# Will this change to a Trainium2 kernel pass its check?

The kernel runs 3 model parts in a row (beit, dsv2, gptneo) on the 8 cores of one Trainium2 chip. It is written with Tile and Bass and kept as a source tree under src/, which a build step joins into one file. The check builds it, runs it in the instruction-level simulator with the race detector on, and compares the outputs with a reference. The source before the change passes.

## The change

~~~diff
--- a/src/beit/attention.py
+++ b/src/beit/attention.py
@@ -4,7 +4,7 @@
 from src.common.gemm import chain
 from src.common.rows import evacuate
 from src.common.section import Section
-from src.common.types import ALU, BF
+from src.common.types import ALU, BF, CORES
 def load_bias(k, b):
     table = k.ins["beit_pos_bias"]
     for h in range(HEADS):
@@ -48,30 +48,42 @@
         h, i = units[u]
         dst = pT[h][:, :, i * 128:(i + 1) * 128]
         done["e", u] = s.on(engine, [turns[u % 2], pT[h]], lambda: evacuate(getattr(nc, engine), dst, turns[u % 2][:], nc), tickets(("T", u)))
-    def product(h):
-        last = [("e", h * TILES + i) for i in range(TILES)]
-        done["O", h] = s.pe([outs[h], b.v, pT[h]], lambda: chain(nc, outs[h][:], [(b.v[:, r, h, :], pT[h][:, r, :]) for r in range(TILES)]), tickets(*last))
-    def divide(h):
+    def product(u):
+        h, i = units[u]
+        cols = slice(i * 128, (i + 1) * 128)
+        done["O", u] = s.pe([outs[h], b.v, pT[h]], lambda: chain(nc, outs[h][:, cols], [(b.v[:, r, h, :], pT[h][:, r, cols]) for r in range(TILES)]), tickets(("e", u)))
+    def divide(h, first, last):
         mine, sums = slice(h * HEAD, (h + 1) * HEAD), slice((1 - h) * HEAD, (2 - h) * HEAD)
-        inverse = softmax.invert(k, s, total[mine, :], total, outs[h][sums, :], outs[h], tickets(("O", h)))
-        for cols, n, at in ((slice(0, FRONT), OWN_FRONT, 0), (slice(FRONT, None), OWN - OWN_FRONT, OWN_FRONT)):
-            view = lambda t, cols=cols, n=n: t[mine, cols].rearrange("p (s i) -> p s i", i=n)
-            s.dve([outs[h], total, b.mix], lambda v=view, a=at, c=n: nc.vector.tensor_tensor(b.mix[mine, :, a:a + c], v(outs[h]), v(total), ALU.mult), [inverse])
-    for step in ((score, 0), (score, 1), (score, 2), (bias, 0), (exp, 0), (bias, 1), (exp, 1), (score, 3), (bias, 2)):
-        step[0](step[1])
+        cols = slice(first * 128, last * 128)
+        inverse = softmax.invert(k, s, total[mine, cols], total, outs[h][sums, cols], outs[h], tickets(("O", h * TILES + last - 1)))
+        if first == 0:
+            move(h, mine, slice(0, FRONT), OWN_FRONT, slice(0, OWN_FRONT), slice(0, CORES), inverse)
+        for lo, hi in pieces(first, last):
+            n = OWN - OWN_FRONT
+            move(h, mine, slice(FRONT + lo * n, FRONT + hi * n), n, slice(OWN_FRONT, OWN), slice(lo, hi), inverse)
+    def move(h, mine, cols, n, at, cores, inverse):
+        view = lambda t: t[mine, cols].rearrange("p (s i) -> p s i", i=n)
+        s.dve([outs[h], total, b.mix], lambda: nc.vector.tensor_tensor(b.mix[mine, cores, at], view(outs[h]), view(total), ALU.mult), [inverse])
+    for u in range(3):
+        score(u)
+        bias(u)
+        exp(u)
+    score(3)
     for u in range(len(units)):
         turn(u)
         if u + 4 < len(units):
             score(u + 4)
-        if u + 2 < len(units):
-            exp(u + 2)
         if u + 3 < len(units):
             bias(u + 3)
-        out(u, "vector" if u % 2 else "scalar")
-        if u == TILES:
-            product(0)
-            divide(0)
-    product(1)
-    divide(1)
+            exp(u + 3)
+        if u > 0:
+            product(u - 1)
+        out(u, "scalar" if u in (3, 6) else "vector")
+    product(len(units) - 1)
+    divide(0, 0, TILES)
+    divide(1, 0, TILES)
     s.run()
+def pieces(first, last):
+    n = OWN - OWN_FRONT
+    return [(-(-(max(first * 128, FRONT) - FRONT) // n), (last * 128 - FRONT) // n)]
 
--- a/src/beit/plan.py
+++ b/src/beit/plan.py
@@ -21,7 +21,7 @@
         self.x = [sb("act", 2 * KB * i, [P, J * P], BF, f"x{i}") for i in range(TILES)]
         self.hn = [sb("act", 8 * KB + 2 * KB * i, [P, J * P], BF, f"hn{i}") for i in range(TILES)]
         self.hT = sb("act", 16 * KB, [P, J, T], BF, "hT")
-        self.xo = sb("act", 41 * KB, [OWN, J * P], BF, "xo")
+        self.xo = sb("w_moe", 50 * KB, [OWN, J * P], BF, "xo")
         self.xoT = sb("act", 47 * KB, [P, J, OWN], F32, "xoT")
     def heads(self):
         sb = self.sb
--- a/src/beit/prologue.py
+++ b/src/beit/prologue.py
@@ -1,5 +1,7 @@
 import concourse.bass as bass
+from src.beit import weights
 from src.beit.config import EPS, FRONT, J, OWN, OWN_FRONT, TILES
+from src.common.gemm import idle
 from src.common.norms import row_stats, rsqrt
 from src.common.rows import evacuate
 from src.common.types import ALU, BF, F32
@@ -10,28 +12,41 @@
     x, eng, rest = k.ins["beit_x"], k.nc.gpsimd, OWN - OWN_FRONT
     eng.dma_start(b.xo[0:OWN_FRONT, :], x[bass.ds(me * OWN_FRONT, OWN_FRONT), :])
     eng.dma_start(b.xo[OWN_FRONT:OWN, :], x[bass.ds(me * rest + FRONT, rest), :])
-def norm(k, b):
+def run(k, b):
+    bank = k.arena.ps("stat", [128, 512])
+    idle(k, bank, b.x[0][:, 0:512], 12)
+    weights.bias(k, b)
+    mv = k.arena.small("mv", [128, TILES, 2], F32)
+    rstd = k.arena.small("rstd1", [128, TILES], F32)
+    def stats(i):
+        row_stats(k, b.x[i], mv[:, i, :], k.arena.small("stats", [128, 2, 6], F32, bufs=2))
+    def scale(i):
+        rsqrt(k, rstd[:, i:i + 2], mv[:, i:i + 2, 1], EPS)
+    def apply(i):
+        k.nc.vector.tensor_scalar(b.hn[i][:], b.x[i][:], mv[:, i, 0:1], rstd[:, i:i + 1], ALU.subtract, ALU.mult)
+    stats(0)
+    stats(1)
+    scale(0)
+    stats(2)
+    apply(0)
+    apply(1)
+    stats(3)
+    scale(2)
+    weights.add_bias(k, b)
+    apply(2)
+    apply(3)
+    weights.gains(k, b)
+    for i in range(TILES):
+        turn(k, b, i)
+        if i == 1:
+            idle(k, bank, b.hn[0][:, 0:512], 4)
+def turn(k, b, i):
     nc = k.nc
-    for pair in range(TILES // 2):
-        mv = k.arena.small("mv", [128, 2, 2], F32, bufs=2)
-        rstd = k.arena.small("rstd1", [128, 2], F32, bufs=2)
-        for i in range(2):
-            stats = k.arena.small("stats", [128, 2, 6], F32, bufs=2)
-            row_stats(k, b.x[2 * pair + i], mv[:, i, :], stats)
-        rsqrt(k, rstd[:], mv[:, :, 1], EPS)
-        for i in range(2):
-            n = 2 * pair + i
-            normed = nc.vector.tensor_scalar(b.hn[n][:], b.x[n][:], mv[:, i, 0:1], rstd[:, i:i + 1], ALU.subtract, ALU.mult)
-    k.order.mark("beit rows", normed)
-def turn(k, b):
-    nc, ident = k.nc, k.consts.ident
-    for i in range(TILES):
-        ps = k.arena.ps("tr", [128, J, 128], BF)
-        cols = b.hn[i][:].rearrange("t (p j) -> t j p", j=J)
-        for j in range(J):
-            nc.tensor.transpose(ps[:, j, :], cols[:, j, :], ident[:])
-        out = b.hT[:, :, i * 128:(i + 1) * 128]
-        evacuate(nc.scalar if i % 2 else nc.vector, out, ps[:], nc)
+    ps = k.arena.ps("tr", [128, J, 128], BF)
+    cols = b.hn[i][:].rearrange("t (p j) -> t j p", j=J)
+    for j in range(J):
+        nc.tensor.transpose(ps[:, j, :], cols[:, j, :], k.consts.ident[:])
+    evacuate(nc.scalar if i % 2 else nc.vector, b.hT[:, :, i * 128:(i + 1) * 128], ps[:], nc)
 def turn_own(k, b):
     nc, ident = k.nc, k.consts.ident
     ps = k.arena.ps("tr", [128, J, OWN], BF)
--- a/src/beit/weights.py
+++ b/src/beit/weights.py
@@ -24,16 +24,17 @@
         (b.wup, [(b.wup[:], i["beit_w_up"][:, :].rearrange("(p j) n -> p j n", j=J))]),
         (b.wdown, [(b.wdown[:], i["beit_w_down"][:, :].rearrange("(p m) n -> p m n", m=M))]),
     ])
-def fold(k, b):
+def bias(k, b):
+    bias = vec(b, "b_a")
+    b.bias_ps, b.row_ps = k.arena.ps("mix", [128, 2]), k.arena.ps("gemm", [1, 128])
+    for w in range(2):
+        chain(k.nc, b.bias_ps[:, w:w + 1], [(b.wqkv[:, w, j, :], bias[:, j:j + 1]) for j in range(J)])
+    chain(k.nc, b.row_ps[:], [(bias[:, j:j + 1], b.wqkv[:, 2, j, :]) for j in range(J)])
+def add_bias(k, b):
+    k.nc.vector.tensor_tensor(b.beff[:, 0:2], b.bias_ps[:], b.cols[:, 0:2], ALU.add)
+    k.nc.vector.tensor_tensor(b.v_row[:], b.row_ps[:], b.bv_row[:], ALU.add)
+def gains(k, b):
     nc = k.nc
-    ps = k.arena.ps("stat", [128, 2])
-    row = k.arena.ps("mix", [1, 128])
-    bias = vec(b, "b_a")
-    for w in range(2):
-        chain(nc, ps[:, w:w + 1], [(b.wqkv[:, w, j, :], bias[:, j:j + 1]) for j in range(J)])
-    chain(nc, row[:], [(bias[:, j:j + 1], b.wqkv[:, 2, j, :]) for j in range(J)])
-    nc.vector.tensor_tensor(b.beff[:, 0:2], ps[:], b.cols[:, 0:2], ALU.add)
-    nc.vector.tensor_tensor(b.v_row[:], row[:], b.bv_row[:], ALU.add)
     nc.scalar.copy(b.gain[:], vec(b, "g_a"))
     slices = b.wqkv[:].rearrange("p w j n -> p j w n")
     fold_gain(k, nc.scalar, slices[:, 0:J // 2], b.gain[:, 0:J // 2], J // 2)
--- a/src/common/gemm.py
+++ b/src/common/gemm.py
@@ -4,12 +4,12 @@
         inst = nc.tensor.matmul(out, lhsT, rhs, start=first and i == 0, stop=last and i == end)
     return inst
 def warm(k, section, bank, rhs, tile, count):
-    def emit():
-        for _ in range(count):
-            inst = k.nc.tensor.matmul(bank[:, 0:rhs.shape[1]], k.consts.ident[:], rhs, start=True, stop=True)
-        return inst
     if count:
-        section.pe([bank, tile, k.consts.ident], emit)
+        section.pe([bank, tile, k.consts.ident], lambda: idle(k, bank, rhs, count))
+def idle(k, bank, rhs, count):
+    for _ in range(count):
+        inst = k.nc.tensor.matmul(bank[:, 0:rhs.shape[1]], k.consts.ident[:], rhs, start=True, stop=True)
+    return inst
 def fold_ranks(nc, out, ident, slots):
     chain(nc, out, [(ident, s) for s in slots])
 
--- a/src/dsv2/close.py
+++ b/src/dsv2/close.py
@@ -1,7 +1,7 @@
-from src.dsv2.config import J, OWN, T
+from src.dsv2.config import J, OWN
 from src.common.gemm import fold_ranks
 from src.common.rows import to_rows
-from src.common.types import ALU, BF, CORES
+from src.common.types import ALU, CORES
 def reduce(k, d, h):
     nc = k.nc
     js = slice(h * J, (h + 1) * J)
@@ -10,9 +10,9 @@
     nc.vector.tensor_tensor(d.y1T[h][:], ps[:], d.x3[:, js, :], ALU.add)
 def rows(k, d, h):
     to_rows(k, d.y1n[h], d.y1T[h], "tr", [k.nc.vector, k.nc.scalar])
-def landing(k, h):
-    return k.nc.dram_tensor(f"y1_rows{h}", [T, J * 128], BF)
-def store(k, d, h, box, rows):
-    box.gather(d.y1n[h][:], "R t d -> S (R t) d")
-    k.nc.sync.dma_start(k.outs[1][:, h * J * 128:(h + 1) * J * 128], rows[:, :])
+def send(d, h, box):
+    box.gather(d.y1n[h][:], "R t d -> S t R d")
+def store(k, d, h):
+    cols = slice(h * J * 128, (h + 1) * J * 128)
+    k.nc.sync.dma_start(k.outs[1][:, cols].rearrange("(r t) d -> t r d", t=OWN), d.rowsR[h][:])
 
--- a/src/dsv2/plan.py
+++ b/src/dsv2/plan.py
@@ -12,9 +12,9 @@
         self.sin = self.small("sinT", [P, T], BF)
         self.own_cos = sb("w_eff", 15 * KB, [P, OWN], BF, "own_cos")
         self.own_sin = sb("w_eff", 15 * KB + 128, [P, OWN], BF, "own_sin")
-        self.staged = sb("w_moe", 0, [P, 2, TILES + 1, 32], BF, "staged")
+        self.staged = sb("w_moe", 44 * KB, [P, 2, TILES + 1, 32], BF, "staged")
     def natural(self):
-        return self.sb("w_moe", KB, [P, 2, P], BF, "natural", bufs=4)
+        return self.sb("w_moe", 45 * KB, [P, 2, P], BF, "natural", bufs=4)
     def raw(self):
         sb = self.sb
         self.wq_raw = sb("w_raw", 0, [P, HALVES, J, HEADS * QDIM], BF, "wq_raw")
@@ -95,4 +95,5 @@
         sb = self.sb
         self.y1T = [sb("act", 27 * KB + 768 * h, [P, J, OWN], BF, f"y1T{h}") for h in range(HALVES)]
         self.y1n = [sb("act", 2 * KB * h, [OWN, J * P], BF, f"y1n{h}") for h in range(HALVES)]
+        self.rowsR = [sb("w_moe", 16 * KB * (h + 1), [OWN, CORES, J * P], BF, f"rowsR{h}") for h in range(HALVES)]
 
--- a/src/schedule.py
+++ b/src/schedule.py
@@ -35,7 +35,7 @@
         begin(k, b, d, g)
         beit(k, b, d)
         dsv2(k, d, b, g)
-        gptneo(k, g, d)
+        tail(k, d, g)
 def begin(k, b, d, g):
     b.weights()
     b.entry()
@@ -60,25 +60,23 @@
     dsv2_weights.second(k, d)
 def beit(k, b, d):
     with k.exchange.open(b.mixR[:]) as (mix,):
-        beit_prologue.turn_own(k, b)
-        beit_merge.prepare(k, b)
-        beit_prologue.norm(k, b)
-        beit_prologue.turn(k, b)
-        beit_weights.fold(k, b)
+        beit_prologue.run(k, b)
         beit_qkv.run(k, b)
         dsv2_fold.natural(k, d)
         beit_attention.run(k, b)
         beit_merge.send(b, mix)
     b.middle()
     with k.exchange.open(*(t[:] for t in b.h2R)) as h2:
+        beit_prologue.turn_own(k, b)
+        beit_merge.prepare(k, b)
         beit_weights.fold_up(k, b)
-        dsv2_fold.tables(k, d)
         beit_merge.run(k, b)
         beit_ffn.norm(k, b, h2)
     beit_close.prepare(k, b)
     b.ffn()
     with k.exchange.open(*(t[:] for t in b.partR)) as part:
         dsv2_weights.gate(k, d, after="beit h1")
+        dsv2_fold.tables(k, d)
         dsv2_fold.weights(k, d)
         beit_ffn.up(k, b)
         beit_ffn.down(k, b, part)
@@ -107,9 +105,6 @@
         dsv2_merge.reduce(k, d)
         dsv2_moe_norm.run(k, d, h3)
     behind_moe(k, d, b, g)
-    with k.exchange.open(*(t[:] for t in (*d.lastR, *d.part7R))) as boxes:
-        dsv2_moe_up.run(k, d)
-        dsv2_moe_down.run(k, d, boxes[:2], boxes[2:])
 def behind_moe(k, d, b, g):
     d.down_weights()
     g.weights()
@@ -123,26 +118,29 @@
     with k.exchange.open(d.xlR[:], rows[:, :, :]) as (xl, y0):
         dsv2_moe_norm.share_last(k, d, xl)
         beit_close.store(k, b, y0, rows)
-def gptneo(k, g, d):
-    gptneo_keys.turn(k, g)
+def tail(k, d, g):
     d.close()
     g.entry()
     g.heads()
     g.close()
-    rows = [dsv2_close.landing(k, h) for h in range(2)]
-    with k.exchange.open(*(r[:, :] for r in rows), g.partR[:]) as (y1a, y1b, y2):
+    with k.exchange.open(*(t[:] for t in (*d.lastR, *d.part7R, *d.rowsR, g.partR))) as (l0, l1, p0, p1, y1a, y1b, y2):
+        dsv2_moe_up.run(k, d)
+        dsv2_moe_down.run(k, d, (l0, l1), (p0, p1))
+        gptneo_keys.turn(k, g)
         dsv2_close.reduce(k, d, 0)
         dsv2_close.rows(k, d, 0)
-        dsv2_close.store(k, d, 0, y1a, rows[0])
+        dsv2_close.send(d, 0, y1a)
         gptneo_enter.run(k, g, d.lastR, d.xlR[:, 7])
+        dsv2_close.store(k, d, 0)
         gptneo_close.prepare(k, g)
         gptneo_qkv.run(k, g)
-        dsv2_close.reduce(k, d, 1)
         gptneo_attention.scores(k, g)
         gptneo_attention.soft(k, g)
+        dsv2_close.reduce(k, d, 1)
         gptneo_attention.mix(k, g)
         gptneo_close.project(k, g, y2)
         dsv2_close.rows(k, d, 1)
-        dsv2_close.store(k, d, 1, y1b, rows[1])
+        dsv2_close.send(d, 1, y1b)
         gptneo_close.store(k, g)
+        dsv2_close.store(k, d, 1)
 
~~~

## Review

The change moves xo from region act at 41 KB to region w_moe at 50 KB, and moves staged and natural in src/dsv2/plan.py inside the same region. This read of src/beit/plan.py asks which tiles the beit plan places, at which offsets and with which sizes, and whether another one lies in w_moe.

~~~text
$ cat -n src/beit/plan.py | sed -n '1,75p'
1	from src.beit.config import HEADS, HID, J, M, OWN, T, TILES
2	from src.common.types import BF, CORES, F32, P
3	KB = 1024
4	class Plan:
5	    def __init__(self, k):
6	        self.sb, self.small = k.arena.sb, k.arena.small
7	    def weights(self):
8	        sb = self.sb
9	        self.wqkv = sb("w_a", 0, [P, 3, J, P], BF, "wqkv")
10	        self.wo = sb("w_a", 6 * KB, [P, CORES, J * P], BF, "wo")
11	        self.wup = sb("w_a", 22 * KB, [P, J, HID], BF, "wup")
12	        self.wdown = sb("w_a", 30 * KB, [P, M, J * P], BF, "wdown")
13	        self.vecs = self.small("vecs", [P, 8, J], BF)
14	        self.cols = self.small("cols", [P, 3 + M], BF)
15	        self.beff = self.small("beff", [P, 3 + M], F32)
16	        self.bv_row = self.small("bv_row", [1, P], BF)
17	        self.v_row = self.small("v_row", [1, P], BF)
18	        self.gain = self.small("gain", [P, J], F32)
19	    def entry(self):
20	        sb = self.sb
21	        self.x = [sb("act", 2 * KB * i, [P, J * P], BF, f"x{i}") for i in range(TILES)]
22	        self.hn = [sb("act", 8 * KB + 2 * KB * i, [P, J * P], BF, f"hn{i}") for i in range(TILES)]
23	        self.hT = sb("act", 16 * KB, [P, J, T], BF, "hT")
24	        self.xo = sb("act", 41 * KB, [OWN, J * P], BF, "xo")
25	        self.xoT = sb("act", 47 * KB, [P, J, OWN], F32, "xoT")
26	    def heads(self):
27	        sb = self.sb
28	        self.qT = sb("act", 24 * KB, [P, T], BF, "qT")
29	        self.kT = sb("act", 25 * KB, [P, T], BF, "kT")
30	        self.v = sb("act", 33 * KB + 512, [P, TILES, HEADS, P], BF, "v")
31	        self.bias = sb("act", 27 * KB, [P, HEADS, 896], BF, "bias")
32	        self.raw_bias = sb("act", 37 * KB, [P, HEADS, 896], BF, "raw_bias")
33	        self.mix = sb("act", 45 * KB, [P, CORES, OWN], BF, "mix")
34	        self.mixR = sb("act", 46 * KB, [P, CORES, OWN], BF, "mixR")
35	    def score(self):
36	        sb = self.sb
37	        s = [sb("act", (16 + 2 * i) * KB, [P, T], F32, f"s{i}") for i in range(3)]
38	        p = [sb("act", 30 * KB + 512 + KB * i, [P, T], BF, f"p{i}") for i in range(3)]
39	        sums = sb("act", 22 * KB, [P, T], F32, "sums")
40	        return s, p, self.small("low", [P, HEADS * TILES], F32), sums
41	    def turned(self):
42	        return [self.sb("act", (37 + 4 * h) * KB, [P, TILES, T], BF, f"pT{h}") for h in range(HEADS)]
43	    def middle(self):
44	        sb = self.sb
45	        self.x1 = sb("act", 28 * KB, [P, J, OWN], F32, "x1")
46	        self.c = sb("act", 30 * KB, [P, J, OWN], F32, "c")
47	        self.sq = sb("act", 32 * KB, [P, J, OWN], BF, "sq")
48	        self.x1b = sb("act", 33 * KB, [P, J, OWN], BF, "x1b")
49	        self.rstd = sb("act", 49 * KB, [P, OWN], F32, "rstd")
50	        self.h2 = [sb("act", 34 * KB + 512 * i, [P, J // 2, OWN], BF, f"h2{i}") for i in range(2)]
51	        self.h2R = [sb("act", 4 * KB * i, [P, CORES, J // 2, OWN], BF, f"h2R{i}") for i in range(2)]
52	    def ffn(self):
53	        sb = self.sb
54	        self.hid = sb("act", 8 * KB, [P, M, T], BF, "hid")
55	        half = J // 2
56	        self.part = [sb("act", (12 + 4 * i) * KB, [P, CORES, half, OWN], BF, f"part{i}") for i in range(2)]
57	        self.partR = [sb("act", (20 + 4 * i) * KB, [P, CORES, half * OWN], BF, f"partR{i}") for i in range(2)]
58	    def close(self):
59	        sb = self.sb
60	        self.y0T = sb("act", 35 * KB, [P, J, OWN], BF, "y0T")
61	        self.y0n = sb("act", 36 * KB, [OWN, J * P], BF, "y0n")
~~~

The lines showed xo placed by line 24 at act 41 KB, where line 42 also puts pT[1], and no line of 1 to 61 placing anything in w_moe. This read of src/dsv2/plan.py asks which tiles lie in w_moe beside xo at 50 KB, staged at 44 KB, natural at 45 KB and rowsR at 16 KB and 32 KB.

~~~text
$ cat -n src/dsv2/plan.py | sed -n '1,80p'
1	from src.dsv2.config import EXPERT, HALVES, HEADS, HTILES, J, L, LAST, N, NOPE, OWN, QDIM, SHARED, T, TILES, VDIM
2	from src.common.types import BF, CORES, F32, P
3	KB = 1024
4	class Plan:
5	    def __init__(self, k):
6	        self.sb, self.small = k.arena.sb, k.arena.small
7	    def tables(self):
8	        sb = self.sb
9	        self.gains = self.small("gains", [P, 2, HALVES, J], BF)
10	        self.g_c = self.small("g_c", [P, L], BF)
11	        self.cos = self.small("cosT", [P, T], BF)
12	        self.sin = self.small("sinT", [P, T], BF)
13	        self.own_cos = sb("w_eff", 15 * KB, [P, OWN], BF, "own_cos")
14	        self.own_sin = sb("w_eff", 15 * KB + 128, [P, OWN], BF, "own_sin")
15	        self.staged = sb("w_moe", 0, [P, 2, TILES + 1, 32], BF, "staged")
16	    def natural(self):
17	        return self.sb("w_moe", KB, [P, 2, P], BF, "natural", bufs=4)
18	    def raw(self):
19	        sb = self.sb
20	        self.wq_raw = sb("w_raw", 0, [P, HALVES, J, HEADS * QDIM], BF, "wq_raw")
21	        self.wkv_raw = sb("w_raw", 12 * KB, [P, HALVES, J, L * P + 64], BF, "wkv_raw")
22	    def attention_weights(self):
23	        sb = self.sb
24	        self.wq = sb("w_eff", 0, [P, J, HEADS * QDIM], BF, "wq")
25	        self.wkv = sb("w_eff", 6 * KB, [P, J, L * P + 64], BF, "wkv")
26	        self.wlift = sb("w_att", 0, [P, L, HEADS * (NOPE + VDIM)], BF, "wlift")
27	        self.wo2 = sb("w_att", 4 * KB, [P, HEADS, N * P], BF, "wo2")
28	    def moe_weights(self):
29	        sb = self.sb
30	        self.wg = sb("w_moe", 0, [P, HALVES, J, EXPERT], BF, "wg")
31	        self.wu = sb("w_moe", 22 * KB, [P, HALVES, J, EXPERT], BF, "wu")
32	        self.wsg = sb("w_moe", 44 * KB, [P, HALVES, J, SHARED], BF, "wsg")
33	        self.wsu = sb("w_moe", 49 * KB + 512, [P, HALVES, J, SHARED], BF, "wsu")
34	    def down_weights(self):
35	        self.wd = self.sb("w_raw", 0, [P, HTILES, N * P], BF, "wd")
36	    def entry(self):
37	        sb = self.sb
38	        self.sq2 = sb("act", 24 * KB, [P, J, OWN], BF, "sq2")
39	        self.rstd2 = sb("act", 26 * KB, [P, OWN], F32, "rstd2")
40	        self.n = sb("act", 0, [P, J, OWN], BF, "n")
41	        self.nR = sb("act", KB, [P, CORES, J, OWN], BF, "nR")
42	    def latents(self):
43	        sb = self.sb
44	        self.lsq = sb("act", 26 * KB + 256, [P, L, OWN], BF, "lsq")
45	        self.lrstd = sb("act", 27 * KB + 256, [P, OWN], F32, "lrstd")
46	        self.lt = sb("act", 27 * KB + 512, [P, L, OWN], F32, "lt")
47	        self.kr = sb("act", 28 * KB + 512, [64, OWN], BF, "kr")
48	        self.krt = sb("act", 28 * KB + 640, [P, 2, OWN], F32, "krt")
49	        self.kv = sb("act", 7 * KB, [P, L + 1, OWN], BF, "kv")
50	        self.kvR = sb("act", 7 * KB + 512, [P, CORES, L + 1, OWN], BF, "kvR")
51	        self.kvC = sb("act", 12 * KB, [P, L + 1, T], BF, "kvC")
52	    def heads(self):
53	        sb = self.sb
54	        self.q = sb("act", 16 * KB, [P, HEADS, T], BF, "q")
55	        self.qr = sb("act", 17 * KB + 512, [P, T], BF, "qr")
56	        self.qrot = sb("act", 18 * KB + 256, [P, T], BF, "qrot")
57	        self.qt = sb("act", 28 * KB, [P, 2, T], F32, "qt")
58	        self.kn = sb("act", 20 * KB, [P, HEADS, T], BF, "kn")
59	        self.v2 = sb("act", 21 * KB + 512, [P, TILES, HEADS * VDIM], BF, "v2")
60	        self.total = sb("act", 33 * KB + 512, [P, T], F32, "total2")
61	        self.mix2 = sb("act", 32 * KB, [P, HEADS, T], BF, "mix2")
62	    def probs(self):
63	        return [self.sb("act", 24 * KB + 768 * i, [P, T], BF, f"p2{i}") for i in range(3)]
64	    def turned(self):
65	        return [self.sb("act", 27 * KB + 2304 * h, [P, TILES, T], BF, f"pT2{h}") for h in range(HEADS)]
66	    def merge(self):
67	        sb = self.sb
68	        self.part5 = [sb("act", 6 * KB * h, [P, CORES, J, OWN], BF, f"part5{h}") for h in range(HALVES)]
69	        self.part5R = [sb("act", (38 + 6 * h) * KB, [P, CORES, J * OWN], BF, f"part5R{h}") for h in range(HALVES)]
70	        self.x3 = sb("act", 24 * KB, [P, N, OWN], F32, "x3")
71	        self.sq3 = sb("act", 27 * KB, [P, N, OWN], BF, "sq3")
72	        self.xg = sb("act", 28 * KB + 512, [P, N, OWN], F32, "xg")
73	        self.h3 = [sb("act", 33 * KB + 512 + 768 * h, [P, J, OWN], BF, f"h3{h}") for h in range(HALVES)]
74	        self.h3R = [sb("act", (12 + 6 * h) * KB, [P, CORES, J, OWN], BF, f"h3R{h}") for h in range(HALVES)]
75	        self.rstd3 = sb("act", 10 * KB + 768, [P, OWN], F32, "rstd3")
76	    def moe(self):
77	        sb = self.sb
78	        self.hid2 = sb("act", 0, [P, HTILES, T], BF, "hid2")
79	        self.part7 = [sb("act", (38 + 6 * h) * KB, [P, CORES, J, OWN], BF, f"part7{h}") for h in range(HALVES)]
80	        self.part7R = [sb("act", (12 + 6 * h) * KB, [P, CORES, J * OWN], BF, f"part7R{h}") for h in range(HALVES)]
~~~

The lines showed wg at 0, wu at 22 KB, wsg at 44 KB and wsu at 49.5 KB in w_moe. Open hazards: rowsR over wg and wu, xo, staged and natural over wsg and wsu, peer writes into rowsR before readers end. This read of src/schedule.py asks at what point of the program each tile is placed and each exchange opened.

~~~text
$ cat -n src/schedule.py | sed -n '28,107p'
28	from src.gptneo import qkv as gptneo_qkv
29	from src.gptneo import weights as gptneo_weights
30	from src.gptneo.plan import Plan as GptneoPlan
31	ORDERED = {mybir.EngineType.PE, mybir.EngineType.Activation, mybir.EngineType.DVE, mybir.EngineType.Pool}
32	def run(tc, ins, outs):
33	    with Machine(tc, ins, outs) as k, tc.manual_schedule(engines=ORDERED):
34	        b, d, g = BeitPlan(k), Dsv2Plan(k), GptneoPlan(k)
35	        begin(k, b, d, g)
36	        beit(k, b, d)
37	        dsv2(k, d, b, g)
38	        gptneo(k, g, d)
39	def begin(k, b, d, g):
40	    b.weights()
41	    b.entry()
42	    beit_prologue.load(k, b)
43	    beit_weights.vectors(k, b)
44	    beit_weights.first(k, b)
45	    b.heads()
46	    beit_attention.load_bias(k, b)
47	    k.consts.build()
48	    me = k.nc.gpsimd.partition_id()
49	    beit_prologue.load_own(k, b, me)
50	    beit_qkv.ones(k, b)
51	    beit_weights.second(k, b)
52	    d.tables()
53	    d.raw()
54	    d.attention_weights()
55	    d.moe_weights()
56	    g.vectors()
57	    dsv2_weights.vectors(k, d, me)
58	    gptneo_weights.vectors(k, g)
59	    dsv2_weights.first(k, d)
60	    dsv2_weights.second(k, d)
61	def beit(k, b, d):
62	    with k.exchange.open(b.mixR[:]) as (mix,):
63	        beit_prologue.turn_own(k, b)
64	        beit_merge.prepare(k, b)
65	        beit_prologue.norm(k, b)
66	        beit_prologue.turn(k, b)
67	        beit_weights.fold(k, b)
68	        beit_qkv.run(k, b)
69	        dsv2_fold.natural(k, d)
70	        beit_attention.run(k, b)
71	        beit_merge.send(b, mix)
72	    b.middle()
73	    with k.exchange.open(*(t[:] for t in b.h2R)) as h2:
74	        beit_weights.fold_up(k, b)
75	        dsv2_fold.tables(k, d)
76	        beit_merge.run(k, b)
77	        beit_ffn.norm(k, b, h2)
78	    beit_close.prepare(k, b)
79	    b.ffn()
80	    with k.exchange.open(*(t[:] for t in b.partR)) as part:
81	        dsv2_weights.gate(k, d, after="beit h1")
82	        dsv2_fold.weights(k, d)
83	        beit_ffn.up(k, b)
84	        beit_ffn.down(k, b, part)
85	    b.close()
86	def dsv2(k, d, b, g):
87	    d.entry()
88	    d.latents()
89	    with k.exchange.open(d.nR[:], d.kvR[:]) as (n, kv):
90	        beit_close.reduce(k, b)
91	        dsv2_enter.run(k, d, b.y0T, n)
92	        dsv2_latent.run(k, d, kv)
93	    d.heads()
94	    d.merge()
95	    with k.exchange.open(*(t[:] for t in d.part5R)) as part:
96	        beit_close.rows(k, b)
97	        dsv2_query.run(k, d)
98	        dsv2_latent.unpack(k, d)
99	        dsv2_lift.run(k, d)
100	        dsv2_weights.up(k, d, after="dsv2 lifted")
101	        dsv2_attention.run(k, d)
102	        dsv2_merge.project(k, d, part)
103	    with k.exchange.open(*(t[:] for t in d.h3R)) as h3:
104	        d.moe()
105	        d.gates()
106	        dsv2_moe_up.spread_gates(k, d)
107	        dsv2_merge.reduce(k, d)
~~~

The lines showed moe_weights placed at line 55 before tables and natural are used, gate at line 81 after mark beit h1, and up at line 100 after mark dsv2 lifted. The change deletes the mark beit rows. This grep over src asks who sets and who awaits each order mark, and which lines name staged, natural or the four moe weights.

~~~text
$ grep -rnE '\.mark\(|after|class Order|\.staged|natural\(|d\.w(g|u|sg|su)\b|\.xo\b|\.natural' src
src/gptneo/weights.py:6:def keys(k, g, after):
src/gptneo/weights.py:7:    k.stream.load([(g.k_past, [(g.k_past[:], k.ins["gptneo_k_past"][:, :, :, :].rearrange("b h s e -> s (b h) e"))])], after)
src/gptneo/weights.py:8:def main(k, g, after):
src/gptneo/weights.py:18:    ], after)
src/schedule.py:69:        dsv2_fold.natural(k, d)
src/schedule.py:81:        dsv2_weights.gate(k, d, after="beit h1")
src/schedule.py:100:        dsv2_weights.up(k, d, after="dsv2 lifted")
src/schedule.py:119:    dsv2_weights.down(k, d, after="dsv2 h1")
src/schedule.py:120:    gptneo_weights.keys(k, g, after="dsv2 h1")
src/schedule.py:121:    gptneo_weights.main(k, g, after="dsv2 h1")
src/common/section.py:7:    def pe(self, tiles, fn, after=()):
src/common/section.py:8:        return self._add("tensor", tiles, fn, after)
src/common/section.py:9:    def act(self, tiles, fn, after=()):
src/common/section.py:10:        return self._add("scalar", tiles, fn, after)
src/common/section.py:11:    def dve(self, tiles, fn, after=()):
src/common/section.py:12:        return self._add("vector", tiles, fn, after)
src/common/section.py:13:    def on(self, engine, tiles, fn, after=()):
src/common/section.py:14:        return self._add(engine, tiles, fn, after)
src/common/section.py:17:    def _add(self, engine, tiles, fn, after):
src/common/section.py:22:        self.ops.append((engine, fn, tuple(after)))
src/common/section.py:32:            for engine, fn, after in self.ops:
src/common/section.py:33:                if after is None:
src/common/section.py:36:                for other, n in after:
src/common/section.py:48:        full = s.pe([bank, *reads], lambda c=chain, p=bank: c(p), after=[free[b]] if free[b] else [])
src/common/section.py:49:        free[b] = s.on(engine, [bank, *tiles], lambda e=evacuate, p=bank: e(p), after=[full])
src/common/stream.py:6:    def load(self, loads, after=None):
src/common/stream.py:14:            if after:
src/common/stream.py:15:                self.k.order.wait(section, after)
src/common/order.py:3:class Order:
src/common/order.py:11:        return self.tc.issue_after(self.marks[name].ins)
src/common/exchange.py:14:            self.k.order.mark(mark, wait)
src/common/softmax.py:13:def invert(k, section, out, out_tile, sums, sums_tile, after):
src/common/softmax.py:14:    a = section.act([sums_tile, out_tile], lambda: k.nc.scalar.activation(out, sums, ACT.Ln), after)
src/beit/prologue.py:11:    eng.dma_start(b.xo[0:OWN_FRONT, :], x[bass.ds(me * OWN_FRONT, OWN_FRONT), :])
src/beit/prologue.py:12:    eng.dma_start(b.xo[OWN_FRONT:OWN, :], x[bass.ds(me * rest + FRONT, rest), :])
src/beit/prologue.py:25:    k.order.mark("beit rows", normed)
src/beit/prologue.py:38:    cols = b.xo[:].rearrange("t (p j) -> t j p", j=J)
src/beit/merge.py:22:    k.order.mark("beit merged", x1)
src/beit/plan.py:24:        self.xo = sb("act", 41 * KB, [OWN, J * P], BF, "xo")
src/dsv2/moe_up.py:30:        expert, shared = ((d.wg, d.wsg), (d.wu, d.wsu))[which]
(59 lines in all)
~~~

The 40 lines printed, of 59, showed mark beit rows set at src/beit/prologue.py:25, issue_after at src/common/order.py:11 and, of src/dsv2, moe_up.py:30 with the four moe weights; none of them names beit rows as a mark to wait for. This grep of src/dsv2 asks who names staged, natural, wg, wu, wsg, wsu or a mark, and whether one of these lines waits on beit rows.

~~~text
$ grep -rnE 'order\.|staged|natural|\.w(g|u|sg|su)\b|beit rows|stream\.|def (gate|up|first|second|vectors|tables|weights)|sync\.|gpsimd\.' src/dsv2
src/dsv2/moe_down.py:25:        k.nc.gpsimd.tensor_copy(d.lastp[h][:], d.part7[h][:, CORES - 1, :, OWN - LAST:])
src/dsv2/moe_up.py:9:    nc.sync.dma_start(d.grow[:], k.ins["dsv2_gates"][:, :].rearrange("t x -> x t"))
src/dsv2/moe_up.py:13:    nc.gpsimd.memset(d.gM[:], 1.0)
src/dsv2/moe_up.py:14:    nc.gpsimd.tensor_copy(d.gM[0:MIXED[0], :], d.gB[0:MIXED[0], :])
src/dsv2/moe_up.py:30:        expert, shared = ((d.wg, d.wsg), (d.wu, d.wsu))[which]
src/dsv2/close.py:17:    k.nc.sync.dma_start(k.outs[1][:, h * J * 128:(h + 1) * J * 128], rows[:, :])
src/dsv2/plan.py:7:    def tables(self):
src/dsv2/plan.py:15:        self.staged = sb("w_moe", 0, [P, 2, TILES + 1, 32], BF, "staged")
src/dsv2/plan.py:16:    def natural(self):
src/dsv2/plan.py:17:        return self.sb("w_moe", KB, [P, 2, P], BF, "natural", bufs=4)
src/dsv2/plan.py:30:        self.wg = sb("w_moe", 0, [P, HALVES, J, EXPERT], BF, "wg")
src/dsv2/plan.py:31:        self.wu = sb("w_moe", 22 * KB, [P, HALVES, J, EXPERT], BF, "wu")
src/dsv2/plan.py:32:        self.wsg = sb("w_moe", 44 * KB, [P, HALVES, J, SHARED], BF, "wsg")
src/dsv2/plan.py:33:        self.wsu = sb("w_moe", 49 * KB + 512, [P, HALVES, J, SHARED], BF, "wsu")
src/dsv2/plan.py:83:    def gates(self):
src/dsv2/fold.py:3:def weights(k, d):
src/dsv2/fold.py:17:def natural(k, d):
src/dsv2/fold.py:22:        nat = d.natural()
src/dsv2/fold.py:24:        c, s = d.staged[0:rows, 0, i, :], d.staged[0:rows, 1, i, :]
src/dsv2/fold.py:30:def tables(k, d):
src/dsv2/lift.py:10:        k.order.mark("dsv2 lifted", kn)
src/dsv2/weights.py:5:def vectors(k, d, me):
src/dsv2/weights.py:8:        nc.gpsimd.dma_start(d.gains[:, n], i["dsv2_" + name][:].rearrange("(h p j) -> p h j", h=HALVES, j=J))
src/dsv2/weights.py:9:    nc.gpsimd.dma_start(d.g_c[:], i["dsv2_g_c"][:].rearrange("(p l) -> p l", l=L))
src/dsv2/weights.py:12:        nc.gpsimd.dma_start(d.staged[:, n, 0:TILES, :], table[:, :].rearrange("(i p) c -> p i c", p=128))
src/dsv2/weights.py:13:        nc.gpsimd.dma_start(d.staged[0:OWN, n, TILES, :], table[bass.ds(me * OWN, OWN), :])
src/dsv2/weights.py:14:def first(k, d):
src/dsv2/weights.py:16:    k.stream.load([
src/dsv2/weights.py:20:def second(k, d, after=None):
src/dsv2/weights.py:22:    k.stream.load([
src/dsv2/weights.py:26:def gate(k, d, after):
src/dsv2/weights.py:27:    k.stream.load([(d.wg, pieces(d.wg, k.ins["dsv2_w_gate"][0]))], after)
src/dsv2/weights.py:28:def up(k, d, after):
src/dsv2/weights.py:30:    k.stream.load([
src/dsv2/weights.py:31:        (d.wu, pieces(d.wu, i["dsv2_w_up"][0])),
src/dsv2/weights.py:32:        (d.wsg, [(d.wsg[:], by_halves(i["dsv2_w_sg"][:, :]))]),
src/dsv2/weights.py:33:        (d.wsu, [(d.wsu[:], by_halves(i["dsv2_w_su"][:, :]))]),
src/dsv2/weights.py:40:    k.stream.load([(d.wd, [
src/dsv2/moe_norm.py:14:    k.nc.gpsimd.tensor_copy(d.xl[:], d.x3[:, :, OWN - LAST:])
~~~

The lines showed no waiter on beit rows in src/dsv2; gate loads wg alone and up loads wu, wsg and wsu after dsv2 lifted, so staged, natural and xo now lie under late loads. The attention pipeline is another hazard of tile reuse. This read of src/beit/attention.py asks which tickets protect each probability, score and turn tile in the new order.

~~~text
$ cat -n src/beit/attention.py | sed -n '1,78p'
1	import concourse.bass as bass
2	from src.beit.config import FRONT, HEAD, HEADS, OWN, OWN_FRONT, TILES
3	from src.common import softmax
4	from src.common.gemm import chain
5	from src.common.rows import evacuate
6	from src.common.section import Section
7	from src.common.types import ALU, BF
8	def load_bias(k, b):
9	    table = k.ins["beit_pos_bias"]
10	    for h in range(HEADS):
11	        src = table[h:h + 1, :]
12	        skewed = bass.AP(tensor=src.tensor, offset=src.offset, ap=[[1, 128], [1, 896]])
13	        k.nc.sync.dma_start(b.raw_bias[:, h, :], skewed)
14	def flip_bias(k, b):
15	    for h in range(HEADS):
16	        for half in range(2):
17	            cols = slice(448 * half, 448 * (half + 1))
18	            ps = k.arena.ps("score", [128, 448])
19	            k.nc.tensor.matmul(ps[:], k.consts.flip[:], b.raw_bias[:, h, cols], start=True, stop=True)
20	            k.nc.scalar.copy(b.bias[:, h, cols], ps[:])
21	def run(k, b):
22	    nc, s = k.nc, Section(k, "beit attention")
23	    units = [(h, i) for h in range(HEADS) for i in range(TILES)]
24	    scores = [k.arena.ps(g, [128, 512], bank=n) for g in ("score", "gemm") for n in range(2)]
25	    turns = [k.arena.ps("tr", [128, TILES, 128], BF, bank=n) for n in range(2)]
26	    outs = [k.arena.ps("mix", [128, 512], bank=0), k.arena.ps("stat", [128, 512], bank=0)]
27	    neg, p, low, total = b.score()
28	    pT = b.turned()
29	    done = {}
30	    tickets = lambda *names: [done[n] for n in names if n in done]
31	    def score(u):
32	        h, i = units[u]
33	        rows, ps = slice(h * HEAD, (h + 1) * HEAD), scores[u % 4]
34	        done["S", u] = s.pe([ps, b.qT, b.kT], lambda: nc.tensor.matmul(ps[:], b.qT[rows, i * 128:(i + 1) * 128], b.kT[rows, :], start=True, stop=True), tickets(("a", u - 4)))
35	    def bias(u):
36	        h, i = units[u]
37	        at = 384 - 128 * i
38	        done["a", u] = s.dve([scores[u % 4], b.bias, neg[u % 3], low], lambda: softmax.add_max(k, neg[u % 3][:], scores[u % 4][:], b.bias[:, h, at:at + 512], low[:, u:u + 1]), tickets(("S", u), ("x", u - 3)))
39	    def exp(u):
40	        done["x", u] = s.act([neg[u % 3], p[u % 3], low], lambda: softmax.exp_negated(k, p[u % 3][:], neg[u % 3][:], low[:, u:u + 1]), tickets(("a", u), ("T", u - 3)))
41	    def turn(u):
42	        def emit():
43	            for r in range(TILES):
44	                inst = nc.tensor.transpose(turns[u % 2][:, r, :], p[u % 3][:, r * 128:(r + 1) * 128], k.consts.ident[:])
45	            return inst
46	        done["T", u] = s.pe([turns[u % 2], p[u % 3], k.consts.ident], emit, tickets(("x", u), ("e", u - 2)))
47	    def out(u, engine):
48	        h, i = units[u]
49	        dst = pT[h][:, :, i * 128:(i + 1) * 128]
50	        done["e", u] = s.on(engine, [turns[u % 2], pT[h]], lambda: evacuate(getattr(nc, engine), dst, turns[u % 2][:], nc), tickets(("T", u)))
51	    def product(h):
52	        last = [("e", h * TILES + i) for i in range(TILES)]
53	        done["O", h] = s.pe([outs[h], b.v, pT[h]], lambda: chain(nc, outs[h][:], [(b.v[:, r, h, :], pT[h][:, r, :]) for r in range(TILES)]), tickets(*last))
54	    def divide(h):
55	        mine, sums = slice(h * HEAD, (h + 1) * HEAD), slice((1 - h) * HEAD, (2 - h) * HEAD)
56	        inverse = softmax.invert(k, s, total[mine, :], total, outs[h][sums, :], outs[h], tickets(("O", h)))
57	        for cols, n, at in ((slice(0, FRONT), OWN_FRONT, 0), (slice(FRONT, None), OWN - OWN_FRONT, OWN_FRONT)):
58	            view = lambda t, cols=cols, n=n: t[mine, cols].rearrange("p (s i) -> p s i", i=n)
59	            s.dve([outs[h], total, b.mix], lambda v=view, a=at, c=n: nc.vector.tensor_tensor(b.mix[mine, :, a:a + c], v(outs[h]), v(total), ALU.mult), [inverse])
60	    for step in ((score, 0), (score, 1), (score, 2), (bias, 0), (exp, 0), (bias, 1), (exp, 1), (score, 3), (bias, 2)):
61	        step[0](step[1])
62	    for u in range(len(units)):
63	        turn(u)
64	        if u + 4 < len(units):
65	            score(u + 4)
66	        if u + 2 < len(units):
67	            exp(u + 2)
68	        if u + 3 < len(units):
69	            bias(u + 3)
70	        out(u, "vector" if u % 2 else "scalar")
71	        if u == TILES:
72	            product(0)
73	            divide(0)
74	    product(1)
75	    divide(1)
76	    s.run()
~~~

Lines 34 to 50 answer it: turn, score, bias and exp each carry a ticket on the last user of their tile, and each such ticket is already registered in the new order. Next hazard: rowsR over wg and wu, written by peers through one merged exchange. This read of src/common/exchange.py asks what each open makes for its boxes.

~~~text
$ cat -n src/common/exchange.py | sed -n '1,80p'
1	from contextlib import contextmanager
2	GROUPS = [list(range(8))]
3	class Box:
4	    def __init__(self, k, cc, dst, landed):
5	        self.k, self.cc, self.dst, self.landed = k, cc, dst, landed
6	    def gather(self, src, pattern, mark=None):
7	        self._send(src, mark, repeat=pattern)
8	    def scatter(self, src, pattern, mark=None):
9	        self._send(src, mark, rearrange=pattern)
10	    def _send(self, src, mark, **form):
11	        inc = self.cc.remote_dma_broadcast_einops(self.dst, src, remote_sem=self.landed, **form)
12	        wait = self.cc.wait_inc(self.landed, inc, acquire=[self.dst], block_collective=mark is not None)
13	        if mark:
14	            self.k.order.mark(mark, wait)
15	class Exchange:
16	    def __init__(self, k):
17	        self.k = k
18	    @contextmanager
19	    def open(self, *dsts):
20	        with self.k.tc.collective(replica_groups=GROUPS, shared_outs=list(dsts), sems=len(dsts)) as cc:
21	            yield [Box(self.k, cc, dst, landed) for dst, landed in zip(dsts, cc.sems)]
~~~

Each open makes one collective with one semaphore per box, and the lines did not show what entry tells peers. The merged open in tail also takes in rowsR and g.partR, ahead of moe_up, moe_down and gptneo_keys.turn. This read of src/gptneo/plan.py asks which bytes g.partR, the keys and the gptneo tiles take, and whether any meet rowsR.

~~~text
$ cat -n src/gptneo/plan.py | sed -n '1,62p'
1	from src.gptneo.config import B, HALVES, HEAD, HEADS, J, N, PAIRS, PAST
2	from src.common.types import BF, CORES, F32, P
3	KB = 1024
4	class Plan:
5	    def __init__(self, k):
6	        self.sb, self.small = k.arena.sb, k.arena.small
7	    def vectors(self):
8	        self.vecs = self.small("vecs3", [P, 3, N], BF)
9	    def weights(self):
10	        sb = self.sb
11	        self.wqkv = sb("w_a", 0, [P, 3, N, HEADS * HEAD], BF, "wqkv3")
12	        self.wo = sb("w_a", 24 * KB, [P, HEADS, N * P], BF, "wo3")
13	    def keys(self):
14	        self.k_past = self.sb("w_eff", 0, [P, PAIRS, HEAD], BF, "k_past")
15	        self.keysT = self.sb("w_eff", 8 * KB, [P, PAIRS, PAST], BF, "keysT")
16	    def values(self):
17	        self.v_past = self.sb("w_att", 0, [P, PAIRS, HEAD], BF, "v_past")
18	    def entry(self):
19	        sb = self.sb
20	        self.x = sb("act", 5 * KB + 512, [P, N, B], BF, "x3b")
21	        self.x32 = sb("act", 6 * KB, [P, N, B], F32, "x32")
22	        self.c = sb("act", 7 * KB, [P, N, B], F32, "c3")
23	        self.sq = sb("act", 8 * KB, [P, N, B], BF, "sq33")
24	        self.hT = sb("act", 9 * KB, [P, N, B], BF, "hT3")
25	        self.rstd = sb("act", 9 * KB + 512, [P, B], F32, "rstd33")
26	    def heads(self):
27	        sb, at = self.sb, 9 * KB + 576
28	        self.q32 = sb("act", at, [P, HEADS, B], F32, "q32")
29	        self.q = sb("act", at + 128, [P, HEADS, B], BF, "q3")
30	        self.prod = sb("act", at + 192, [P, PAIRS], F32, "prod")
31	        self.v = sb("act", at + 320, [P, PAIRS], F32, "v3")
32	        self.sT = sb("act", at + 448, [P, PAIRS], F32, "sT")
33	        self.pT = sb("act", at + 576, [P, PAIRS], BF, "pT3")
34	        self.pv = sb("act", at + 640, [P, PAIRS], F32, "pv")
35	        self.mix = sb("act", at + 768, [P, HEADS, B], BF, "mix3")
36	        self.s = sb("act", 29 * KB, [PAIRS, PAST + 1], F32, "s3")
37	        self.p = sb("act", 29 * KB + 544, [PAIRS, PAST + 1], BF, "p3")
38	        self.pn = sb("act", 29 * KB + 832, [PAIRS, P], BF, "pn")
39	        self.small = sb("act", 29 * KB + 1088, [PAIRS, 4], F32, "small3")
40	    def close(self):
41	        sb = self.sb
42	        self.part = sb("act", 30 * KB + 512, [P, N * B], BF, "part9")
43	        self.partR = sb("w_moe", 0, [P, CORES, N * B], BF, "part9R")
44	        self.yT = sb("act", 31 * KB, [P, N, B], BF, "y2T")
45	        self.y = sb("w_moe", 4 * KB, [B, N * P], BF, "y2n")
~~~

The lines put g.partR at w_moe 0 and y2n at 4 KB, keys and keysT in w_eff, so of the shown w_moe tiles wg lies under partR. Tiles of gptneo and dsv2 close are now placed before moe_up uses hid2. This grep of src/common/arena.py asks how the arena places overlapping tiles and PSUM banks.

~~~text
$ grep -rnE 'def (sb|ps|small|wait|mark|issue|load|build|open|__init__)|REGION|"w_|"act"|"stat"|"mix"|"gemm"|"tr"|alloc|pool|tile\(|release|bank|overlap|manual|bufs' src/common/arena.py
6:REGIONS = {
8:    "w_a": (6 * KB, 38 * KB),
9:    "w_raw": (44 * KB, 30 * KB),
10:    "w_eff": (74 * KB, 16 * KB),
11:    "w_att": (90 * KB, 12 * KB),
12:    "w_moe": (102 * KB, 55 * KB),
13:    "act": (157 * KB, 50 * KB),
15:BANKS = {"tr": (0, 2), "score": (2, 2), "gemm": (4, 2), "mix": (6, 1), "stat": (7, 1)}
17:    def __init__(self, tc):
22:        self.sbuf = self.stack.enter_context(self.tc.tile_pool(name="arena", bufs=1))
23:        self.psum = self.stack.enter_context(self.tc.tile_pool(name="banks", bufs=1, space=bass.MemoryType.PSUM))
27:    def sb(self, region, at, shape, dtype, name, bufs=1):
28:        start, size = REGIONS[region]
33:        assert at % 32 == 0 and at + width * bufs <= size, (region, name, at, width, bufs, size)
34:        return self.sbuf.tile(list(shape), dtype, offset=start + at, bufs=bufs, tag=f"{name}@{start + at}", name=name)
35:    def small(self, name, shape, dtype, bufs=1):
41:            self.cursor += -(-width // 32) * 32 * bufs
42:        return self.sb("const", self.places[name], shape, dtype, name, bufs)
43:    def ps(self, group, shape, dtype=F32, bank=None, bufs=None, name="ps"):
45:        if bank is not None:
46:            first, count = first + bank, 1
47:        return self.psum.tile(list(shape), dtype, offset=first * BANK, bufs=bufs or count, tag=f"{group}{first}x{bufs or count}", name=name, padded_shape=None)
~~~

Line 34 of the arena shows tiles as pool slots at a fixed offset; whether placing one waits or frees is not in those lines. The open question that weighs most is that rowsR and partR are opened while moe_up still reads wg and wu. This grep of lib/concourse for shared_outs asks where the collective and wait_inc are made.

~~~text
$ grep -rnE 'shared_outs|def collective|def wait_inc|block_collective|def remote_dma_broadcast' lib/concourse
(library or docs, not printed)
~~~

The grep pointed to lib/concourse/tile.py, where the collective class begins before line 692 and wait_inc stands at 727. This read of lines 600 to 679 asks on which queue a collective's ready signal and transfers go.

~~~text
$ cat -n lib/concourse/tile.py | sed -n '600,679p'
(library or docs, not printed)
~~~

Lines 600 to 679 put a collective's ready signal and transfers on the Pool queue, but did not show whether the signal goes out at entry or ahead of the first send. Whether moe_up's reads of wg and wu under rowsR are covered stays open. This grep of lib/concourse/tile.py for ready asks where the signal is built.

~~~text
$ grep -rnE '[Rr]eady signal|_ready|signal_ready|first (send|transfer|use)|lazily|barrier_signal|release_for|WAR|overlap.*shared|len\(.*sems|num_coll|MAX_.*SEM' lib/concourse/tile.py
(library or docs, not printed)
~~~

The grep showed barrier signals of a collective built around lines 2422 to 2527 of lib/concourse/tile.py; that code was not read. Left unread: fold.py, moe_up's and moe_down's bodies, gptneo attention's PSUM use and the ring size. The remaining question is whether the merged exchange and the moved tiles keep their order.

## Verdict

1. The change delays turn_own and tables, moves xo from act to w_moe and staged and natural inside w_moe, splits the attention product per unit, and merges two exchanges so that y1 lands in SBUF rowsR.
2. beit/plan.py:24 and 42: xo at act 41 KB would meet pT[1], now used before turn_own; at w_moe 50 KB it does not. xoT at 47 KB stays above mixR at 46 KB.
3. dsv2/plan.py:30-33 and weights.py:26-33: gate, now ahead of tables, loads wg alone. The new places of staged, natural and xo lie under wsg and wsu, which up loads later, after dsv2 lifted (schedule.py:100).
4. attention.py:34-50: the S, a, x, T and e tickets are all registered before use in the new order. Each product reads columns that its own e ticket covers.
5. The main risk is rowsR at 16 and 32 KB and partR at 0 over wg and wu, opened before moe_up. A peer's y1 or y2 send likely follows its receipt of every core's moe_down data, hence every core's moe_up. part7R over h3R (plan.py:74, 80) was opened ahead of moe_up too, which supports but does not close this.
6. gptneo/plan.py:14-15: keys lie in w_eff, clear of rowsR and partR.
7. Open, weighed as unlikely: seven ring slots, the 48-partition destination, PSUM around the moved reduce, and waiters on beit rows outside the printed lines.

Forecast: passes.

## The check

~~~text
tile_stack_beit_dsv2_gptneo.py: 45 modules, 1551 lines
Relative error of output 0 in the simulator: 3.499e-03
Relative error of output 1 in the simulator: 6.154e-03
Relative error of output 2 in the simulator: 6.750e-03
1 passed
~~~

## What the pass rests on

The changed kernel passed with errors below 0.007 on three outputs. Its safety rests much on xo leaving act 41 KB, where pT[1] is written before turn_own now reads xo. This grep of docs asks what happens when a tile at a fixed offset overlaps an older one that is still to be read: a wait for release or a stale read.

~~~text
$ grep -rnE 'offset=|overlap|releas(e|ed|es) .*(tile|slot)|tile slot' docs
(library or docs, not printed)
~~~

The deciding readers of xo are in the prologue. This read of src/beit/prologue.py asks which engine reads xo in turn_own in the changed source.

~~~text
$ cat -n src/beit/prologue.py | sed -n '8,60p'
8	def load(k, b):
9	    for i in range(TILES):
10	        k.nc.sync.dma_start(b.x[i][:], k.ins["beit_x"][i * 128:(i + 1) * 128, :])
11	def load_own(k, b, me):
12	    x, eng, rest = k.ins["beit_x"], k.nc.gpsimd, OWN - OWN_FRONT
13	    eng.dma_start(b.xo[0:OWN_FRONT, :], x[bass.ds(me * OWN_FRONT, OWN_FRONT), :])
14	    eng.dma_start(b.xo[OWN_FRONT:OWN, :], x[bass.ds(me * rest + FRONT, rest), :])
15	def run(k, b):
16	    bank = k.arena.ps("stat", [128, 512])
17	    idle(k, bank, b.x[0][:, 0:512], 12)
18	    weights.bias(k, b)
19	    mv = k.arena.small("mv", [128, TILES, 2], F32)
20	    rstd = k.arena.small("rstd1", [128, TILES], F32)
21	    def stats(i):
22	        row_stats(k, b.x[i], mv[:, i, :], k.arena.small("stats", [128, 2, 6], F32, bufs=2))
23	    def scale(i):
24	        rsqrt(k, rstd[:, i:i + 2], mv[:, i:i + 2, 1], EPS)
25	    def apply(i):
26	        k.nc.vector.tensor_scalar(b.hn[i][:], b.x[i][:], mv[:, i, 0:1], rstd[:, i:i + 1], ALU.subtract, ALU.mult)
27	    stats(0)
28	    stats(1)
29	    scale(0)
30	    stats(2)
31	    apply(0)
32	    apply(1)
33	    stats(3)
34	    scale(2)
35	    weights.add_bias(k, b)
36	    apply(2)
37	    apply(3)
38	    weights.gains(k, b)
39	    for i in range(TILES):
40	        turn(k, b, i)
41	        if i == 1:
42	            idle(k, bank, b.hn[0][:, 0:512], 4)
43	def turn(k, b, i):
44	    nc = k.nc
45	    ps = k.arena.ps("tr", [128, J, 128], BF)
46	    cols = b.hn[i][:].rearrange("t (p j) -> t j p", j=J)
47	    for j in range(J):
48	        nc.tensor.transpose(ps[:, j, :], cols[:, j, :], k.consts.ident[:])
49	    evacuate(nc.scalar if i % 2 else nc.vector, b.hT[:, :, i * 128:(i + 1) * 128], ps[:], nc)
50	def turn_own(k, b):
51	    nc, ident = k.nc, k.consts.ident
52	    ps = k.arena.ps("tr", [128, J, OWN], BF)
53	    cols = b.xo[:].rearrange("t (p j) -> t j p", j=J)
54	    for j in range(J):
55	        nc.tensor.transpose(ps[:, j, :], cols[:, j, :], ident[:OWN, :OWN])
56	    nc.scalar.copy(b.xoT[:], ps[:])
~~~

The grep pointed to docs/trainium-docs/programming-models/02-tile.md lines 48 to 65 on overlapping tiles; the prologue shows turn_own's transposes of xo on the tensor engine at lines 54 to 55. This read asks whether a first write waits for later uses of an older overlapping tile, which decides between a deadlock and a stale read of xo.

~~~text
$ cat -n docs/trainium-docs/programming-models/02-tile.md | sed -n '46,66p'
(library or docs, not printed)
~~~

The page says of tiles placed with offset= that the first write to one waits for the last use of those written before on its bytes. xo is written by load_own and now last used after attention, so on the bytes of pT[1] it should hold up that tile's first write. This patch is to find out what the build does when xo lies at act 41 KB again.

The change issues turn_own after attention, so xo stays live until then. Its place at w_moe 50 KB keeps it off pT[1] at act 41 KB. Back at act 41 KB, pT[1] should wait for the last use of xo, the tensor engine's transposes in turn_own. These stand behind the product matmuls of attention on the same ordered engine, and those of head 1 read pT[1]. This cycle should make Tile's scheduler refuse the kernel at the build.

~~~diff
--- a/src/beit/plan.py
+++ b/src/beit/plan.py
@@ -21,7 +21,7 @@
         self.x = [sb("act", 2 * KB * i, [P, J * P], BF, f"x{i}") for i in range(TILES)]
         self.hn = [sb("act", 8 * KB + 2 * KB * i, [P, J * P], BF, f"hn{i}") for i in range(TILES)]
         self.hT = sb("act", 16 * KB, [P, J, T], BF, "hT")
-        self.xo = sb("w_moe", 50 * KB, [OWN, J * P], BF, "xo")
+        self.xo = sb("act", 41 * KB, [OWN, J * P], BF, "xo")
         self.xoT = sb("act", 47 * KB, [P, J, OWN], F32, "xoT")
     def heads(self):
         sb = self.sb
~~~

deadlock: Tile's scheduler should stop the build with a tile slot deadlock, because pT1, needed by an instruction from src/common/section.py:31, likely waits for the release of xo, whose last readers in turn_own stand behind attention on the tensor engine.

~~~text
tile_stack_beit_dsv2_gptneo.py: 45 modules, 1551 lines
E   concourse.bass_interp.DeadlockException: Deadlock detected!
E   Tile wd_1606 (needed by I-2837, InstRemoteWaitInc from src/common/stream.py:11) is waiting for a slot of tag 'wd@45056' of pool 'arena' (bufs=1); live tiles on the bytes of that tag's free slots: wkv_raw_225, wq_raw_224.
E   Tile wqkv3_1607 (needed by I-2847, InstRemoteWaitInc from src/common/stream.py:11) is waiting for a slot of tag 'wqkv3@6144' of pool 'arena' (bufs=1); live tiles on the bytes of that tag's free slots: wo_103, wup_104.
E   Tile v_past_1611 (needed by I-2852, InstRemoteWaitInc from src/common/stream.py:11) is waiting for a slot of tag 'v_past@92160' of pool 'arena' (bufs=1); live tiles on the bytes of that tag's free slots: wlift_228, wo2_229.
E   Tile wo3_1608 (needed by I-2857, InstRemoteWaitInc from src/common/stream.py:11) is waiting for a slot of tag 'wo3@30720' of pool 'arena' (bufs=1); live tiles on the bytes of that tag's free slots: wdown_105, wup_104.
E   Tile wsg_232 (needed by I-2779, InstRemoteWaitInc from src/common/stream.py:11) is waiting for a slot of tag 'wsg@149504' of pool 'arena' (bufs=1); live tiles on the bytes of that tag's free slots: natural_455, natural_459, natural_463, natural_467.
E   Tile pT1_488 (needed by I-2717, InstRemoteWaitInc from src/common/section.py:31) is waiting for a slot of tag 'pT1@202752' of pool 'arena' (bufs=1); live tiles on the bytes of that tag's free slots: xo_121.
E   If tiles on the same bytes must be live at the same time, give one of them other bytes, for example with offset= or a larger ring window.
Core 0 deadlocked waiting for tile slot wd_1606 (space=SB, bytes=3670016, tag=Some("wd@45056_arena_95")) in I-2837
Core 0 deadlocked waiting for tile slot wqkv3_1607 (space=SB, bytes=3145728, tag=Some("wqkv3@6144_arena_95")) in I-2847
Core 0 deadlocked waiting for tile slot v_past_1611 (space=SB, bytes=1048576, tag=Some("v_past@92160_arena_95")) in I-2852
Core 0 deadlocked waiting for tile slot wo3_1608 (space=SB, bytes=1048576, tag=Some("wo3@30720_arena_95")) in I-2857
Core 0 deadlocked waiting for tile slot wsg_232 (space=SB, bytes=720896, tag=Some("wsg@149504_arena_95")) in I-2779
Core 0 deadlocked waiting for tile slot pT1_488 (space=SB, bytes=524288, tag=Some("pT1@202752_arena_95")) in I-2717
(cores stuck: [0]; every core's waits and its program are in check.log)
1 failed
~~~

## Why

The change issues turn_own after attention and moves xo from act 41 KB, where src/beit/plan.py also places pT[1], to w_moe 50 KB. 02-tile.md says of tiles placed with offset= that the first write to one waits for the last use of those written before on its bytes. With xo alone put back, Tile's scheduler stopped the build: pT1, needed by an instruction from src/common/section.py:31, waited for a slot whose live tile was xo. The transposes of xo in turn_own follow, on the tensor engine, the attention matmuls that read pT[1]. The runs do not isolate the moves of staged and natural, the attention tickets or the merged exchange.

To carry away: xo on pT[1]'s bytes held with turn_own before attention and failed with it after, while at w_moe 50 KB it held after.

Read before the verdict: src/beit/plan.py:1-75, src/dsv2/plan.py:1-80, src/schedule.py:28-107, src/beit/attention.py:1-78, src/common/exchange.py:1-80, src/gptneo/plan.py:1-62, lib/concourse/tile.py:600-679.
